# Will this change to a Trainium2 kernel pass its check?

The kernel runs 3 model parts in a row (internvit, dcn, santa) on the 8 cores of one Trainium2 chip. It is written with Tile and Bass and kept as a source tree under src/, which a build step joins into one file. The check builds it, runs it in the instruction-level simulator with the race detector on, and compares the outputs with a reference. The source before the change passes.

## The change

~~~diff
--- a/src/dcn/cross1.py
+++ b/src/dcn/cross1.py
@@ -12,6 +12,7 @@
             z1 = pp[2][:, i, :].rearrange("p (m q) -> p m q", m=2)
             z = product(k, f, z1, k.stream.view("c1"), lambda j: x1all[:, j // 2, j % 2, :], 16)
             f.finish(z, x1all)
+            k.stream.issue(f, "sd1", z)
             f.dve.wait(z)
             for m in range(2):
                 t = f.dve.tick(nc.vector.scalar_tensor_tensor(four(x2[:, m, :]), four(z1[:, m, :]), k.tail.col(cfg.N + "b_c1", m), d.own[:, 4 * i : 4 * i + 4, m, :], ALU.add, ALU.mult))
--- a/src/dcn/rows.py
+++ b/src/dcn/rows.py
@@ -14,15 +14,13 @@
     for m in free:
         f.finish(m, y0a, pp[1])
     f.finish(t, d.yT, k.c.ident)
-def turn_half_b(k, vm):
-    nc, pp = k.nc, k.arena.pp
-    with k.flows.section("vit_rows_b") as f:
-        bank = pp[2][:, 0, :].bitcast(BF16)
-        for j in range(8):
-            h, c = j // 4, j % 4 * P
-            ins = nc.tensor.transpose(bank[64 * h : 64 * h + 64, c : c + P], vm.y0B[:, j, :], k.c.ident[:])
-        t = f.pe.tick(ins)
-        f.act.wait(t)
-        f.finish(f.act.tick(nc.scalar.copy(vm.y0r[:], bank[:, 0:512])), vm.y0r, pp[2])
-        f.finish(t, vm.y0B, k.c.ident)
+def turn_half_b(k, f, vm, pair):
+    nc, bank = k.nc, pair[:, 0, :].bitcast(BF16)
+    for j in range(8):
+        h, c = j // 4, j % 4 * P
+        ins = nc.tensor.transpose(bank[64 * h : 64 * h + 64, c : c + P], vm.y0B[:, j, :], k.c.ident[:])
+    t = f.pe.tick(ins)
+    f.act.wait(t)
+    f.finish(f.act.tick(nc.scalar.copy(vm.y0r[:], bank[:, 0:512])), vm.y0r, pair)
+    f.finish(t, vm.y0B)
 
--- a/src/internvit/mlp.py
+++ b/src/internvit/mlp.py
@@ -8,7 +8,7 @@
     with k.flows.section("vit_mlp_a") as f:
         b = Half(k, f, v, m, "B", pp[3][:, 1, 0:128], f.pool)
         o = b.project(pp[3][:, 0, :].rearrange("p (k q) -> p k q", k=8))
-        k.stream.issue(f, "su3", o)
+        k.stream.issue(f, "su2", o)
         f.finish(o, v.gotB, k.stream.slot("wo0"), k.stream.slot("wo1"))
         b.residual()
         up = Up(k, f, m, "A")
--- a/src/santa/down.py
+++ b/src/santa/down.py
@@ -1,20 +1,19 @@
 from src.common.types import P
-def down(k, f, s, hid, banks):
-    nc, free, marks = k.nc, {}, {}
+def down(k, f, s, banks, between):
+    nc, free = k.nc, {}
     w = [k.stream.view(f"sd{j}") for j in range(4)]
     for n in range(16):
         i, core = n // 8, n % 8
         m, bank = 2 * core + i, banks[n % 4][:, 0:192]
+        if n == 8:
+            between()
         f.pe.wait(free.get(n - 4))
         for j in range(8):
-            f.pe.wait(hid[j])
-            k.stream.ready(f.pe, f"sd{j // 2}")
             ins = nc.tensor.matmul(bank, w[j // 2][:, j % 2, m * P : (m + 1) * P], s.hid[:, j, :], start=j == 0, stop=j == 7)
         z = f.pe.tick(ins)
         part = (s.part0, s.part1)[i]
-        lane = (f.dve, f.act)[n % 2]
+        lane, copy = ((f.dve, nc.vector.tensor_copy), (f.act, nc.scalar.copy))[n % 2]
         lane.wait(z)
-        copy = nc.vector.tensor_copy if n % 2 == 0 else nc.scalar.copy
         free[n] = lane.tick(copy(part[:, core, :], bank))
         if core >= 6:
             f.finish(free[n], part)
--- a/src/santa/mlp.py
+++ b/src/santa/mlp.py
@@ -1,22 +1,28 @@
+from src.dcn.rows import turn_half_b
 from src.internvit.mlp import share
 from src.santa.down import down
 from src.santa.up import Norm, spread, up
 from src.common.pe import warm
-def run(k, s, vm):
-    nc, pp = k.nc, k.arena.pp
-    with k.flows.section("santa_mlp") as f:
+def run_up(k, s, vm):
+    pp = k.arena.pp
+    with k.flows.section("santa_up") as f:
         rows = spread(k, f, s, pp[2])
         warm(k, pp[0][:, 0, :], 16)
         norm = Norm(k, f, s, rows, pp[2])
         hid = up(k, f, s, norm, [pp[i // 2][:, i % 2, :].rearrange("p (m q) -> p m q", m=2) for i in range(4)])
         k.stream.issue(f, "sd3", norm.h[1])
         f.pool.wait(norm.h[4])
-        f.pe.wait(norm.last)
         share(k, f, vm, "B", pp[3], None, None)
-        f.pe.wait((f.dve.sem, f.dve.n, f.dve.section))
-        z, last = down(k, f, s, hid, [pp[2 + i // 2][:, i % 2, :] for i in range(4)])
-        f.finish(hid[-1], pp[0], pp[1], s.tt, s.mv, s.rs, s.yall, s.st3all, k.tail.cols, k.c.eps5, k.c.ones)
-        f.finish(last[0], pp[2], pp[3])
-        f.finish(last[1], pp[2], pp[3])
-        f.finish(z, s.hid, s.h, k.c.identf, *(k.stream.slot(f"s{n}{j}") for n in "ud" for j in range(4)))
+        f.finish(norm.last, pp[2], s.mv, s.yall, s.st3all)
+        f.finish(norm.h[15], s.tt, s.rs, k.c.eps5)
+        f.finish(hid[-1], pp[0], pp[1], s.hid, k.tail.cols)
+        f.end(s.h, k.c.ones, k.c.identf, *(k.stream.slot(f"su{j}") for j in range(4)), lanes=("pe",))
+def run_down(k, s, vm):
+    pp = k.arena.pp
+    with k.flows.section("santa_down") as f:
+        banks = [pp[2 + i // 2][:, i % 2, :] for i in range(4)]
+        z, last = down(k, f, s, banks, lambda: turn_half_b(k, f, vm, pp[1]))
+        for m in last:
+            f.finish(m, pp[2], pp[3])
+        f.finish(z, s.hid, k.c.ident, *(k.stream.slot(f"sd{j}") for j in range(4)))
 
--- a/src/schedule.py
+++ b/src/schedule.py
@@ -4,7 +4,6 @@
 from src.common.types import BF16, P
 from src.dcn import config as dcn
 from src.dcn import cross0, cross1, finish, weights
-from src.dcn.rows import turn_half_b
 from src.dcn import plan as dplan
 from src.internvit import config as vit
 from src.internvit import enter, half_b, ln1
@@ -81,21 +80,21 @@
         finish.run(k, d, m, s)
         line.landed(line.gather(s.st3all[:], d.st3[:], "R p b c -> S p R b c"), s.st3all[:])
         line.landed(line.gather(s.yall[:], d.y1T[:], "R p m t -> S p R m t"), s.yall[:])
-        smlp.run(k, s, m)
+        smlp.run_up(k, s, m)
         for every, half in ((s.every1a, 0), (s.every1b, 1)):
             line.to_first(lambda r: every[:, r], d.y1[:, 2 * half : 2 * half + 2], every)
         store(k, s, "0a")
         store(k, s, "1")
         pair(line, m.gB[:], m.sB[:])
+        vmlp.total(k, m, "B")
+        smlp.run_down(k, s, m)
         line.landed(line.swap(s.got0[:], s.part0[:], "R p s t -> s p R t"), s.got0[:])
-        vmlp.total(k, m, "B")
+        line.to_first(lambda r: s.every0[:, r], m.y0r[:], s.every0)
         line.landed(line.swap(s.got1[:], s.part1[:], "R p s t -> s p R t"), s.got1[:])
-        turn_half_b(k, m)
-        line.to_first(lambda r: s.every0[:, r], m.y0r[:], s.every0)
+        store(k, s, "0b")
         for i in range(2):
             reduce(k, s, d, i)
             for every, n, y2 in ((s.every2a, P, s.y2a), (s.every2b, 64, s.y2b)):
                 line.to_first(lambda r: every[0:n, r, i], y2[0:n, i], every)
-        store(k, s, "0b")
         store(k, s, "2")
 
~~~

## Review

The change splits the SANTA perceptron section into santa_up and santa_down, moves turn_half_b inside the second one, and changes the issue calls: one for sd1 is added in cross1, and the one for su3 in vit_mlp_a now names su2. Which files make up src/, so that the stream and flow code can be found?

~~~text
$ wc -l src/*
    1 src/NAME
  206 src/build.py
   35 src/common/arena.py
   23 src/common/consts.py
   46 src/common/exchange.py
   49 src/common/flow.py
   17 src/common/kernel.py
   22 src/common/norm.py
   30 src/common/params.py
    5 src/common/pe.py
   29 src/common/stream.py
    9 src/common/types.py
    8 src/dcn/config.py
   76 src/dcn/cross0.py
   48 src/dcn/cross1.py
   66 src/dcn/finish.py
   51 src/dcn/plan.py
   27 src/dcn/rows.py
   21 src/dcn/weights.py
   87 src/internvit/attend.py
   18 src/internvit/config.py
   65 src/internvit/enter.py
   31 src/internvit/feed.py
   44 src/internvit/half_b.py
   69 src/internvit/ln1.py
   67 src/internvit/mlp.py
   50 src/internvit/norm2.py
   59 src/internvit/plan.py
   59 src/internvit/qkv.py
   23 src/main.py
    8 src/santa/config.py
   34 src/santa/down.py
   21 src/santa/mlp.py
   24 src/santa/plan.py
   52 src/santa/up.py
  100 src/schedule.py
 1580 total
~~~

The listing named src/common/flow.py (49 lines) as the flow code and src/common/stream.py (29 lines) as the weight stream. How do finish, end, tick and wait in flow.py record ticks, and what does closing a section require?

~~~text
$ cat -n src/common/flow.py | sed -n '1,49p'
1	from contextlib import contextmanager
2	ENGINES = ("pe", "act", "dve", "pool", "sp")
3	SETS = 3
4	class Lane:
5	    def __init__(self, eng, sem, section):
6	        self.eng, self.sem, self.section, self.n, self.seen = eng, sem, section, 0, {}
7	    def tick(self, ins):
8	        ins.then_inc(self.sem, 1)
9	        self.n += 1
10	        return (self.sem, self.n, self.section)
11	    def wait(self, *marks):
12	        for mark in marks:
13	            if mark is not None and mark[2] == self.section and self.seen.get(id(mark[0]), 0) < mark[1]:
14	                self.seen[id(mark[0])] = mark[1]
15	                self.eng.wait_ge(mark[0], mark[1])
16	class Flow:
17	    def __init__(self, done, lanes, section):
18	        self.done, self.lanes, self.section, self.loads = done, lanes, section, {}
19	        for name, lane in lanes.items():
20	            setattr(self, name, lane)
21	    def load(self, lane, sem, out, in_):
22	        lane.eng.dma_start(out=out, in_=in_).then_inc(sem, 16)
23	        self.loads[sem] = self.loads.get(sem, 0) + 16
24	        return (sem, self.loads[sem], self.section)
25	    def finish(self, mark, *tensors):
26	        self.done.setdefault(mark[:2], []).extend(t[:] for t in tensors)
27	    def end(self, *tensors, lanes=ENGINES):
28	        for name in lanes:
29	            if self.lanes[name].n:
30	                self.finish((self.lanes[name].sem, self.lanes[name].n), *tensors)
31	class Flows:
32	    def __init__(self, tc):
33	        nc = tc.nc
34	        self.tc, self.count = tc, 0
35	        self.engines = dict(pe=nc.tensor, act=nc.scalar, dve=nc.vector, pool=nc.gpsimd, sp=nc.sync)
36	        self.sems = [{e: tc.alloc_semaphore(f"{e}{i}") for e in ENGINES} for i in range(SETS)]
37	    @contextmanager
38	    def section(self, name):
39	        sems = self.sems[self.count % SETS]
40	        self.count += 1
41	        done = {}
42	        flow = Flow(done, {e: Lane(self.engines[e], sems[e], self.count) for e in ENGINES}, self.count)
43	        with self.tc.tile_critical(name=name, done=done):
44	            yield flow
45	            for lane in flow.lanes.values():
46	                if lane.n:
47	                    done.setdefault((lane.sem, lane.n), [])
48	            for sem, n in flow.loads.items():
49	                done.setdefault((sem, n), [])
~~~

The listing gave src/common/stream.py as 29 lines, which hold the weight stream that sd1, sd3, su2 and su3 go through. Which queue, semaphore and slot does each issue use, and what does ready wait for?

~~~text
$ cat -n src/common/stream.py | sed -n '1,29p'
1	class Stream:
2	    def __init__(self, tc, arena):
3	        self.arena = arena
4	        self.sems = [tc.alloc_semaphore(f"slot_{i}") for i in range(len(arena.ring))]
5	        self.keys, self.loads, self.slots, self.marks = [], {}, {}, {}
6	        self.next = 0
7	    def plan(self, loads, slots):
8	        for (key, parts), slot in zip(loads, slots, strict=True):
9	            self.keys.append(key)
10	            self.loads[key], self.slots[key] = parts, slot
11	    def slot(self, key):
12	        return self.arena.ring[self.slots[key]]
13	    def view(self, key, part=0):
14	        at = 0
15	        for i, (_, (a, b)) in enumerate(self.loads[key]):
16	            if i == part:
17	                return self.slot(key)[:, at : at + a * b].rearrange("p (a b) -> p a b", a=a)
18	            at += a * b
19	    def issue(self, flow, upto, credit=None):
20	        flow.sp.wait(credit)
21	        last = self.keys.index(upto)
22	        while self.next <= last:
23	            key = self.keys[self.next]
24	            for part, (src, _) in enumerate(self.loads[key]):
25	                self.marks[key] = flow.load(flow.sp, self.sems[self.slots[key]], self.view(key, part), src)
26	            flow.finish(self.marks[key], self.slot(key))
27	            self.next += 1
28	    def ready(self, lane, key):
29	        lane.wait(self.marks[key])
~~~

In flow.py a mark of another section is skipped by wait (line 13), and done pairs tensors with ticks; stream.py increments one semaphore per slot by 16 per part, and flow.load counts from zero per section. The listing gave src/schedule.py as 100 lines, the order in which all sections and exchanges are called. What does the old end of schedule.py do in order?

~~~text
$ cat -n src/schedule.py | sed -n '80,100p'
80	                line.landed(line.gather(t[:], src[:], pattern), t[:])
81	        finish.run(k, d, m, s)
82	        line.landed(line.gather(s.st3all[:], d.st3[:], "R p b c -> S p R b c"), s.st3all[:])
83	        line.landed(line.gather(s.yall[:], d.y1T[:], "R p m t -> S p R m t"), s.yall[:])
84	        smlp.run(k, s, m)
85	        for every, half in ((s.every1a, 0), (s.every1b, 1)):
86	            line.to_first(lambda r: every[:, r], d.y1[:, 2 * half : 2 * half + 2], every)
87	        store(k, s, "0a")
88	        store(k, s, "1")
89	        pair(line, m.gB[:], m.sB[:])
90	        line.landed(line.swap(s.got0[:], s.part0[:], "R p s t -> s p R t"), s.got0[:])
91	        vmlp.total(k, m, "B")
92	        line.landed(line.swap(s.got1[:], s.part1[:], "R p s t -> s p R t"), s.got1[:])
93	        turn_half_b(k, m)
94	        line.to_first(lambda r: s.every0[:, r], m.y0r[:], s.every0)
95	        for i in range(2):
96	            reduce(k, s, d, i)
97	            for every, n, y2 in ((s.every2a, P, s.y2a), (s.every2b, 64, s.y2b)):
98	                line.to_first(lambda r: every[0:n, r, i], y2[0:n, i], every)
99	        store(k, s, "0b")
100	        store(k, s, "2")
~~~

The change edits src/internvit/mlp.py at the issue of su3 and calls share and total across the new sections. What do section vit_mlp_a, share and total do with the pp banks, slots and marks?

~~~text
$ cat -n src/internvit/mlp.py | sed -n '1,67p'
1	from src.internvit import config as cfg
2	from src.internvit.feed import Up, down
3	from src.internvit.norm2 import Half
4	from src.common.pe import warm
5	from src.common.types import ALU, GELU, wide
6	def first(k, v, m):
7	    nc, pp = k.nc, k.arena.pp
8	    with k.flows.section("vit_mlp_a") as f:
9	        b = Half(k, f, v, m, "B", pp[3][:, 1, 0:128], f.pool)
10	        o = b.project(pp[3][:, 0, :].rearrange("p (k q) -> p k q", k=8))
11	        k.stream.issue(f, "su3", o)
12	        f.finish(o, v.gotB, k.stream.slot("wo0"), k.stream.slot("wo1"))
13	        b.residual()
14	        up = Up(k, f, m, "A")
15	        up.part(0)
16	        b.mean()
17	        b.center()
18	        up.part(1)
19	        b.variance()
20	        b.finish()
21	        b.carry()
22	        nc.scalar.preload_act_table_set(GELU)
23	        for g in range(4):
24	            if g > 1:
25	                up.part(g)
26	            up.gelu(g)
27	        f.finish(up.done[3], m.hA, *(k.stream.slot(f"up{j}") for j in range(4)))
28	        f.finish(b.rsm, pp[3], k.c.eps6)
29	        f.finish(b.sqm, m.xhB)
30	        f.finish(b.varied, m.xhB, m.sqB, m.rsB, k.c.ones)
31	        f.finish(b.carried, m.rsB, m.cB, m.x2B, v.xb, m.db)
32	        f.finish(up.out[3], pp[0], pp[1])
33	        done = down(k, f, m, pp[2], up.out)
34	        share(k, f, m, "A", pp[2], done, b.carried)
35	        f.finish(done, m.hid, *(k.stream.slot(f"down{j}") for j in range(4)))
36	def second_up(k, m, beside, fold, flag):
37	    pp = k.arena.pp
38	    with k.flows.section("vit_up_b") as f:
39	        beside(f)
40	        up = Up(k, f, m, "B")
41	        for g in range(4):
42	            up.part(g)
43	            up.gelu(g)
44	        fold(f)
45	        f.pool.wait(up.done[3])
46	        f.finish(f.pool.tick(k.nc.gpsimd.memset(flag[:], 1.0)), flag)
47	        d = down(k, f, m, pp[3], up.out, range(8))
48	        f.pe.tick(warm(k, pp[2][:, 0, :], 20))
49	        f.end(pp[2], k.c.ones, lanes=("pe",))
50	        f.finish(d, m.hid, pp[3], *(k.stream.slot(f"down{j}") for j in range(2)))
51	        f.finish(up.done[3], m.hB, *(k.stream.slot(f"up{j}") for j in range(4)))
52	        f.finish(up.out[3], k.late.cols, pp[0], pp[1])
53	def share(k, f, m, h, pair, done, carried):
54	    nc = k.nc
55	    out = pair[:].rearrange("p b (m q) -> p (b m) q", m=4)
56	    ls = wide(k.late.block(cfg.N + "ls_m", cfg.KB), cfg.OWN)
57	    c, x2, s = (getattr(m, n + h) for n in ("c", "x2", "s"))
58	    f.dve.wait(done, carried)
59	    f.finish(f.dve.tick(nc.vector.tensor_mul(s[:], out[:, :, 64:128], ls)), s)
60	    t = f.dve.tick(nc.vector.tensor_mul(c[:], out[:, :, 0:64], ls))
61	    f.dve.wait(t)
62	    o = f.dve.tick(nc.vector.tensor_add(c[:], c[:], x2[:]))
63	    f.finish(o, c, x2, pair, k.late.cols)
64	def total(k, m, h):
65	    with k.flows.section("vit_total_" + h) as f:
66	        c, g, y = (getattr(m, n + h) for n in ("c", "g", "y0"))
67	        f.finish(f.pool.tick(k.nc.gpsimd.tensor_tensor(y[:], c[:], g[:], ALU.add)), c, g, y)
~~~

The change drops santa/mlp.py's waits on norm.last and the vector lane, and takes other last readers such as norm.h[15]. What do spread, Norm and up in src/santa/up.py tick, and which ticks end the use of each tile?

~~~text
$ cat -n src/santa/up.py | sed -n '1,52p'
1	from src.santa import config as cfg
2	from src.common.types import ACT, ALU, GELU, P
3	def spread(k, f, s, bank):
4	    nc, c = k.nc, k.c
5	    for b in range(3):
6	        ins = nc.vector.bn_aggr(s.mv[:, b, :], s.st3all[:, :, b, :])
7	    m = f.dve.tick(ins)
8	    f.act.wait(m)
9	    r = f.act.tick(nc.scalar.activation(s.rs[:], s.mv[:, :, 1], ACT.Ln, bias=c.eps5[:]))
10	    f.act.wait(r)
11	    r = f.act.tick(nc.scalar.activation(s.rs[:], s.rs[:], ACT.Exp, scale=-0.5))
12	    nc.scalar.preload_act_table_set(GELU)
13	    f.pe.wait(m, r)
14	    for i in range(2):
15	        for b in range(3):
16	            col = s.mv[:, b, 0:1] if i == 0 else s.rs[:, b : b + 1]
17	            ins = nc.tensor.matmul(bank[:, i, 64 * b : 64 * b + 64], col.broadcast_to([P, P]), c.identf[:, 1::2], start=b == 0, stop=b == 2, skip_group_check=True)
18	    return f.pe.tick(ins)
19	class Norm:
20	    def __init__(self, k, f, s, spread, rows):
21	        self.k, self.f, self.s, self.spread, self.rows, self.h = k, f, s, spread, rows, {}
22	    def block(self, j):
23	        k, f, s, nc = self.k, self.f, self.s, self.k.nc
24	        t = s.tt[:, j % 4, :]
25	        f.dve.wait(self.spread, self.h.get(j - 4))
26	        m = f.dve.tick(nc.vector.tensor_tensor(t, s.yall[:, j // 2, j % 2, :], self.rows[:, 0, 0:192], ALU.subtract))
27	        f.dve.wait(m)
28	        m = self.last = f.dve.tick(nc.vector.tensor_tensor(t, t, self.rows[:, 1, 0:192], ALU.mult))
29	        f.act.wait(m)
30	        self.h[j] = f.act.tick(nc.scalar.activation(s.h[:, j, :], t, ACT.Identity, bias=k.tail.col(cfg.N + "b_m", j), scale=k.tail.col(cfg.N + "g_m", j)))
31	def up(k, f, s, norm, banks):
32	    nc = k.nc
33	    w = [k.stream.view(f"su{j}") for j in range(4)]
34	    def mul(m, j):
35	        return nc.tensor.matmul(banks[m // 2][:, m % 2, 0:192], w[j // 4][:, j % 4, m * P : (m + 1) * P], s.h[:, j, :], start=j == 0 and m % 2 == 0, stop=j == 15, skip_group_check=True)
36	    for j in range(12):
37	        norm.block(j)
38	        f.pe.wait(norm.h[j])
39	        for m in range(8):
40	            mul(m, j)
41	    for j in range(12, 16):
42	        norm.block(j)
43	    out = []
44	    for bank in range(4):
45	        for m in (2 * bank, 2 * bank + 1):
46	            for j in range(12, 16):
47	                f.pe.wait(norm.h[j])
48	                ins = mul(m, j)
49	        f.act.wait(f.pe.tick(ins))
50	        for m in (2 * bank, 2 * bank + 1):
51	            out.append(f.act.tick(nc.scalar.activation(s.hid[:, m, :], banks[bank][:, m % 2, 0:192], ACT.Gelu_apprx_tanh, bias=k.tail.col(cfg.N + "b_up", m))))
52	    return out
~~~

santa/up.py showed that norm.h[15] is the last read of s.tt and hid[-1] the last write of s.hid. The change drops hid from the arguments of down, adds between, and calls it between output tiles 7 and 8. How do the old lines of down.py wait, which marks does it return, and what does reduce do afterwards?

~~~text
$ cat -n src/santa/down.py | sed -n '1,34p'
1	from src.common.types import P
2	def down(k, f, s, hid, banks):
3	    nc, free, marks = k.nc, {}, {}
4	    w = [k.stream.view(f"sd{j}") for j in range(4)]
5	    for n in range(16):
6	        i, core = n // 8, n % 8
7	        m, bank = 2 * core + i, banks[n % 4][:, 0:192]
8	        f.pe.wait(free.get(n - 4))
9	        for j in range(8):
10	            f.pe.wait(hid[j])
11	            k.stream.ready(f.pe, f"sd{j // 2}")
12	            ins = nc.tensor.matmul(bank, w[j // 2][:, j % 2, m * P : (m + 1) * P], s.hid[:, j, :], start=j == 0, stop=j == 7)
13	        z = f.pe.tick(ins)
14	        part = (s.part0, s.part1)[i]
15	        lane = (f.dve, f.act)[n % 2]
16	        lane.wait(z)
17	        copy = nc.vector.tensor_copy if n % 2 == 0 else nc.scalar.copy
18	        free[n] = lane.tick(copy(part[:, core, :], bank))
19	        if core >= 6:
20	            f.finish(free[n], part)
21	    return z, (free[14], free[15])
22	def reduce(k, s, d, i):
23	    nc, pp, got = k.nc, k.arena.pp, (s.got0, s.got1)[i]
24	    with k.flows.section(f"santa_reduce{i}") as f:
25	        for b, (n, y2) in enumerate(((128, s.y2a), (64, s.y2b))):
26	            t, o = slice(b * P, b * P + n), pp[i][:n, b, 0:P]
27	            for r in range(8):
28	                nc.tensor.matmul(o, got[:, r, t], k.c.ident[:], start=r == 0, stop=False)
29	            z = f.pe.tick(nc.tensor.matmul(o, d.y1T[:, i, t], k.c.ident[:], start=False, stop=True))
30	            f.dve.wait(z)
31	            m = f.dve.tick(nc.vector.tensor_add(y2[:n, i, :], o, s.bd[:n, i * P : (i + 1) * P]))
32	            f.finish(m, y2)
33	        f.finish(m, s.bd, pp[i])
34	        f.finish(z, got, d.y1T, k.c.ident)
~~~

How does src/common/exchange.py send, count and land swaps, to_first and pairs?

~~~text
$ cat -n src/common/exchange.py | sed -n '1,46p'
1	from contextlib import contextmanager
2	from concourse import mybir
3	from concourse.replica_groups import get_cc_xor_peer_info, get_hbm_peer
4	from src.common.types import CORES, GROUPS
5	class Line:
6	    def __init__(self, tc, cc):
7	        self.tc, self.cc, self.used = tc, cc, 0
8	    def _sem(self):
9	        self.used += 1
10	        return self.cc.sems[self.used - 1]
11	    def gather(self, out, mine, pattern):
12	        sem = self._sem()
13	        return sem, self.cc.remote_dma_broadcast_einops(out, mine, remote_sem=sem, repeat=pattern)
14	    def meet(self, flags, flag):
15	        sem, inc = self.gather(flags[:], flag[:], "R p c -> S p R c")
16	        self.cc.wait_inc(sem, inc, acquire=[flags[:]], block_collective=True)
17	    def swap(self, out, mine, pattern):
18	        sem = self._sem()
19	        return sem, self.cc.remote_dma_broadcast_einops(out, mine, remote_sem=sem, rearrange=pattern)
20	    def to_sibling(self, out, mine):
21	        sem = self._sem()
22	        for arm in self.tc.SwitchCoreId([mybir.EngineType.Pool], n=128):
23	            peer = get_hbm_peer(arm.pa)
24	            self.cc.remote_dma(out, mine, remote_sem=sem, pid=peer.peer_pid, routing_id=peer.peer_routing_id, dma_engine_mask=peer.peer_dma_mask)
25	        return sem, 16
26	    def to_first(self, slot, mine, every):
27	        sem = self._sem()
28	        route = lambda core, rank, node: get_cc_xor_peer_info(core, rank, node_id_4=node)
29	        total = sum(bin(route(r, r, 0).peer_dma_mask).count("1") for r in range(1, CORES))
30	        self.tc.nc.sync.dma_start(out=slot(0), in_=mine)
31	        for arm in self.tc.SwitchCoreId([mybir.EngineType.Pool], n=128):
32	            rank = arm.logical % CORES
33	            if rank:
34	                to = route(arm.logical, rank, arm.node_id_4)
35	                self.cc.remote_dma(slot(rank), mine, remote_sem=sem, pid=to.peer_pid, routing_id=to.peer_routing_id, dma_engine_mask=to.peer_dma_mask)
36	            else:
37	                self.cc.wait_inc(sem, total, acquire=[every[:]])
38	    def landed(self, arrival, *tiles):
39	        self.cc.wait_inc(arrival[0], arrival[1], acquire=list(tiles))
40	class Exchange:
41	    def __init__(self, k):
42	        self.k = k
43	    @contextmanager
44	    def line(self, n, outs):
45	        with self.k.tc.collective(replica_groups=GROUPS, sems=n, shared_outs=outs) as cc:
46	            yield Line(self.k.tc, cc)
~~~

exchange.py gives each transfer its own semaphore in call order and puts to_first's wait_inc in the first core's arm. Sections rest on tile_critical with a done map. Which docs lines state how a critical section waits at entry, resets its semaphores, or may use a semaphore again?

~~~text
$ grep -rnE tile_critical docs
(library or docs, not printed)
~~~

The docs grep pointed to programming-models/02-tile.md lines 118 to 140 for critical sections. What does that page say about which engines wait at entry, what done must list, and when the semaphores may serve again?

~~~text
$ cat -n docs/trainium-docs/programming-models/02-tile.md | sed -n '114,190p'
(library or docs, not printed)
~~~

The page says that with done a body's instruction waits for earlier work on its tensors and later users wait for listed values, that counts add up across sections, and that the drains stay where done omits a tensor written in the context or placed with alloc_sbuf_tensor_at. What stands in src/dcn/rows.py, including the other user of y0r or pp[1]?

~~~text
$ cat -n src/dcn/rows.py | sed -n '1,27p'
1	from src.common.types import BF16, P
2	def turn_half_a(k, f, d, y0a):
3	    nc, pp = k.nc, k.arena.pp
4	    banks, free = [pp[1][:, i, :].bitcast(BF16) for i in range(2)], [None, None]
5	    for b in range(4):
6	        f.pe.wait(free[b % 2])
7	        for j in range(8):
8	            for r in range(2):
9	                ins = nc.tensor.transpose(banks[b % 2][64 * r : 64 * r + 64, j * P : (j + 1) * P], d.yT[:, 2 * b + r, j, :], k.c.ident[:])
10	        t = f.pe.tick(ins)
11	        lane, copy = (f.dve, nc.vector.tensor_copy) if b % 2 else (f.act, nc.scalar.copy)
12	        lane.wait(t)
13	        free[b % 2] = lane.tick(copy(y0a[:, b, :], banks[b % 2]))
14	    for m in free:
15	        f.finish(m, y0a, pp[1])
16	    f.finish(t, d.yT, k.c.ident)
17	def turn_half_b(k, vm):
18	    nc, pp = k.nc, k.arena.pp
19	    with k.flows.section("vit_rows_b") as f:
20	        bank = pp[2][:, 0, :].bitcast(BF16)
21	        for j in range(8):
22	            h, c = j // 4, j % 4 * P
23	            ins = nc.tensor.transpose(bank[64 * h : 64 * h + 64, c : c + P], vm.y0B[:, j, :], k.c.ident[:])
24	        t = f.pe.tick(ins)
25	        f.act.wait(t)
26	        f.finish(f.act.tick(nc.scalar.copy(vm.y0r[:], bank[:, 0:512])), vm.y0r, pp[2])
27	        f.finish(t, vm.y0B, k.c.ident)
~~~

Does the changed kernel pass the check, as the lines read suggest?

## Verdict

1. Changes: sd1 is issued in cross1; santa_mlp becomes santa_up and santa_down; turn_half_b runs on pp[1] between tiles 7 and 8; total, every0 and store 0b move earlier.
2. Lost waits (ready, hid, norm.last, DVE): they ordered one body. With done, Tile makes santa_down wait for sd slots, s.hid, pp[2] and pp[3], listed by issue, hid[-1], norm.last and share's last tick.
3. Listed ticks: norm.last is the last read of rows and follows the last read of yall; norm.h[15] of tt; the last PE tick follows the su, h and identf reads. No tensor seen is left out, so no drain.
4. turn_half_b: pp[1] is free at hid[-1]; y0B comes from total B; the ACT copy lists pp[1] before reduce1.
5. Semaphores: three sets still rotate over equally many sections.
6. Weightiest, a Pool or SP cycle: the other cores send every0 after gB and y0B, none needing got1. The same order holds on each core, so no cycle. The scheduler's own order was not seen; the residual risk is small.

Forecast: passes.

## The check

~~~text
tile_stack_internvit_dcn_santa.py: 34 modules, 1412 lines
Relative error of output 0 in the simulator: 2.823e-03
Relative error of output 1 in the simulator: 4.592e-03
Relative error of output 2 in the simulator: 5.191e-03
1 passed
~~~

## What the pass rests on

The check passed, with relative errors 2.823e-03, 4.592e-03 and 5.191e-03. santa_down now has no wait of its own for hid and rests on the listed ticks. How do the lines of src/santa/mlp.py list s.hid, and is the listing line unique there?

~~~text
$ cat -n src/santa/mlp.py | sed -n '1,28p'
1	from src.dcn.rows import turn_half_b
2	from src.internvit.mlp import share
3	from src.santa.down import down
4	from src.santa.up import Norm, spread, up
5	from src.common.pe import warm
6	def run_up(k, s, vm):
7	    pp = k.arena.pp
8	    with k.flows.section("santa_up") as f:
9	        rows = spread(k, f, s, pp[2])
10	        warm(k, pp[0][:, 0, :], 16)
11	        norm = Norm(k, f, s, rows, pp[2])
12	        hid = up(k, f, s, norm, [pp[i // 2][:, i % 2, :].rearrange("p (m q) -> p m q", m=2) for i in range(4)])
13	        k.stream.issue(f, "sd3", norm.h[1])
14	        f.pool.wait(norm.h[4])
15	        share(k, f, vm, "B", pp[3], None, None)
16	        f.finish(norm.last, pp[2], s.mv, s.yall, s.st3all)
17	        f.finish(norm.h[15], s.tt, s.rs, k.c.eps5)
18	        f.finish(hid[-1], pp[0], pp[1], s.hid, k.tail.cols)
19	        f.end(s.h, k.c.ones, k.c.identf, *(k.stream.slot(f"su{j}") for j in range(4)), lanes=("pe",))
20	def run_down(k, s, vm):
21	    pp = k.arena.pp
22	    with k.flows.section("santa_down") as f:
23	        banks = [pp[2 + i // 2][:, i % 2, :] for i in range(4)]
24	        z, last = down(k, f, s, banks, lambda: turn_half_b(k, f, vm, pp[1]))
25	        for m in last:
26	            f.finish(m, pp[2], pp[3])
27	        f.finish(z, s.hid, k.c.ident, *(k.stream.slot(f"sd{j}") for j in range(4)))
~~~

The wait for s.hid seems to be the one that santa_down needs most, as its matmuls read what ACT writes in santa_up. Which docs lines say how the race detector decides that two accesses race, by time or by order?

~~~text
$ grep -rnE 'RaceCondition|race detector' docs
(library or docs, not printed)
~~~

Line 18 of src/santa/mlp.py lists s.hid once, at hid[-1]. Does listing s.hid at hid[0] instead, with pp[0], pp[1] and the columns left at hid[-1], make the check fail, and with which message?

santa_down has no wait of its own for s.hid: the old f.pe.wait(hid[j]) is gone, and Tile makes the PE wait for the value that line 18 of src/santa/mlp.py lists. hid[-1] is the ACT tick of the eighth GELU. Listed at hid[0], s.hid counts as finished after the first of eight, while its other seven blocks may still be unwritten. The matmuls of the first output tile then read blocks 1 to 7 without an order behind ACT's writes, so the race detector should report s.hid.

~~~diff
--- a/src/santa/mlp.py
+++ b/src/santa/mlp.py
@@ -15,7 +15,8 @@
         share(k, f, vm, "B", pp[3], None, None)
         f.finish(norm.last, pp[2], s.mv, s.yall, s.st3all)
         f.finish(norm.h[15], s.tt, s.rs, k.c.eps5)
-        f.finish(hid[-1], pp[0], pp[1], s.hid, k.tail.cols)
+        f.finish(hid[0], s.hid)
+        f.finish(hid[-1], pp[0], pp[1], k.tail.cols)
         f.end(s.h, k.c.ones, k.c.identf, *(k.stream.slot(f"su{j}") for j in range(4)), lanes=("pe",))
 def run_down(k, s, vm):
     pp = k.arena.pp
~~~

Data race: the build succeeds, then the run stops with a RaceCondition on santa2_hid between an ACT activation of santa_up and a PE matmul of santa_down; a bad-read message on the same tile is the less likely outcome.

~~~text
tile_stack_internvit_dcn_santa.py: 34 modules, 1413 lines
E   concourse.bass_interp.WorkerRaceCondition: Worker process crashed during simulation: 1 (exit code 1), 2 (exit code 1), 3 (exit code 1), 4 (exit code 1), 5 (exit code 1), 6 (exit code 1), 7 (exit code 1), 8 (exit code 1)
E   Worker 1 raised bass_rust.RaceCondition: Single-core race (core 0)
E   READ(timed_kernel/santa2_hid_239) without proper synchronization with prior op WRITE(timed_kernel/santa2_hid_239) which is Activation instruction #147, but this READ is only synchronized with Activation instructions through #146.
E   Prior Instruction I-3034 : ACT Activation out=[dt.bfloat16@timed_kernel/santa2_hid_239_set+192:[[1536, 128], [1, 192]]] in=[dt.float32@pp0_set+256:[[1024, 128], [1, 192]], dt.float32@timed_kernel/dcn_cols2_198_set+40:[[47, 128], [1, 1]], 1, 0] func=ActivationFunctionType.Gelu_apprx_tanh  update:S[act1]++1 layer=timed_kernel
E   Current Instruction I-3487 :  PE Matmult out=[dt.float32@pp2_set:[[1024, 128], [1, 192]]] in=[dt.bfloat16@timed_kernel/santa2_hid_239_set+192:[[1536, 128], [1, 192]], dt.bfloat16@timed_kernel/ring18_112_set+2048:[[4096, 128], [1, 128]]] start_tensor_calc=False stop_tensor_calc=False tile_size=(128, 128) tile_position=(0, 0)  layer=timed_kernel
E   Prior WRITE AP: PhysicalAccessPattern(ap=[[1536, 128], [1, 192]], offset=192, dtype=dt.bfloat16, dynamic_ap_info=None, memref='timed_kernel/santa2_hid_239', memsetref='timed_kernel/santa2_hid_239_set', shape_register=None, bass_ap=None)
E   Current READ AP: PhysicalAccessPattern(ap=[[1536, 128], [1, 192]], offset=192, dtype=dt.bfloat16, dynamic_ap_info=None, memref='timed_kernel/santa2_hid_239', memsetref='timed_kernel/santa2_hid_239_set', shape_register=None, bass_ap=None)
E   Shadow view of prior WRITE:1645
E   Shadow view of current READ:1645
E   Prior Instruction Traceback:
E     File "test_sim_stack_internvit_dcn_santa.py", line 1161, in test_tile_stack_internvit_dcn_santa
E       _rtest()
E     File "test_sim_stack_internvit_dcn_santa.py", line 867, in test_tile_stack_internvit_dcn_santa
E       _ret = tile_stack_internvit_dcn_santa_kernel(tc, ins, outs)
E     File "src/main.py:23, in tile_stack_internvit_dcn_santa_kernel
E       schedule__run(k)
E     File "src/schedule.py:83, in schedule__run
E       santa_mlp__run_up(k, s, m)
E     File "src/santa/mlp.py:12, in santa_mlp__run_up
E       hid = santa_up__up(k, f, s, norm, [pp[i // 2][:, i % 2, :].rearrange("p (m q) -> p m q", m=2) for i in range(4)])
E     File "src/santa/up.py:51, in santa_up__up
E       out.append(f.act.tick(nc.scalar.activation(s.hid[:, m, :], banks[bank][:, m % 2, 0:192], common_types__ACT.Gelu_apprx_tanh, bias=k.tail.col(santa_config__N + "b_up", m))))
E   Current Instruction Traceback:
E     File "test_sim_stack_internvit_dcn_santa.py", line 1161, in test_tile_stack_internvit_dcn_santa
E       _rtest()
E     File "test_sim_stack_internvit_dcn_santa.py", line 867, in test_tile_stack_internvit_dcn_santa
E       _ret = tile_stack_internvit_dcn_santa_kernel(tc, ins, outs)
E     File "src/main.py:23, in tile_stack_internvit_dcn_santa_kernel
E       schedule__run(k)
E     File "src/schedule.py:90, in schedule__run
E       santa_mlp__run_down(k, s, m)
E     File "src/santa/mlp.py:25, in santa_mlp__run_down
E       z, last = santa_down__down(k, f, s, banks, lambda: dcn_rows__turn_half_b(k, f, vm, pp[1]))
E     File "src/santa/down.py:12, in santa_down__down
E       ins = nc.tensor.matmul(bank, w[j // 2][:, j % 2, m * common_types__P : (m + 1) * common_types__P], s.hid[:, j, :], start=j == 0, stop=j == 7)
E   caused by RuntimeError: in instruction I-3487: OpDebugInfo(OpDebugInfoData { op_name: None, tensorizer_id: None, filename: Some("tile_stack_internvit_dcn_santa.py"), lineno: Some(344), bass_funcname: Some("santa_down__down"), kernel_name: Some("test_tile_stack_internvit_dcn_santa:timed_kernel"), 
E   (The other workers' errors are in this exception's `raised`, and on stderr.)
1 failed
~~~

## Why

In the changed kernel, down in src/santa/down.py no longer waits for hid[j]. Its order behind ACT's GELU writes of s.hid rests on src/santa/mlp.py, where section santa_up lists s.hid at hid[-1], the eighth GELU's tick. That version passed. With s.hid alone listed at hid[0], the run stopped with a RaceCondition: a PE matmul read block 1 (offset 192), written by Activation #147, but was synchronized only through #146. That isolates this listing; the runs do not isolate the changed issue calls, turn_half_b's move to pp[1], or the new order of the every0 and got1 transfers.

In these runs, down's matmuls held where each s.hid block's read stood behind that block's GELU tick, by a wait or a listed value, and failed where the listed value covered the first block alone.

Read before the verdict: src/common/flow.py:1-49, src/common/stream.py:1-29, src/schedule.py:80-100, src/internvit/mlp.py:1-67, src/santa/up.py:1-52, src/santa/down.py:1-34, src/common/exchange.py:1-46, docs/trainium-docs/programming-models/02-tile.md:114-190, src/dcn/rows.py:1-27.
